# Will this change to a Trainium2 kernel pass its check?

The kernel runs 3 model parts in a row (nomic, lumina, bloom560) on the 8 cores of one Trainium2 chip. It is written with Tile and Bass and kept as a source tree under src/, which a build step joins into one file. The check builds it, runs it in the instruction-level simulator with the race detector on, and compares the outputs with a reference. The source before the change passes.

## The change

~~~diff
--- a/src/nomic/flow.py
+++ b/src/nomic/flow.py
@@ -37,8 +37,13 @@
         core.params.vector(f"n_{name}", core.ins[f"nomic_{name}"])
     l_in.vectors(core)
     core.params.load([*b_cache.vectors(core), *l_bound.gains(core)])
+def ping(core, exchange, name, marks):
+    i = ["decided", "valued", "atted", "mixed", "projected"].index(name)
+    for r in (1, 2, 4):
+        exchange.post(f"ping_{name}_{r}", lambda q, r=r: [(0, core.t["ping_dst"][16 * r:16 * r + 16, 8 * i:8 * i + 8], core.t["ping_src"][0:16, :])] if q == r else [], marks)
 def layer(core, exchange):
     pe, v, act = core.nc.tensor, core.nc.vector, core.nc.scalar
+    core.dve.by(v.memset(core.t["ping_src"][:, :], 0.0))
     core.warm(core.banks.slot[4], 12)
     core.ident_ready.wait(pe)
     prep.turn_x(core, core.banks.ring(5, 6, 7, 3))
@@ -87,6 +92,8 @@
     core.padded.wait(pe)
     fork = Fork(core, core.t["n_bound"]["flag"][:, :], [decided])
     free = [*core.now(), came.left]
+    ping(core, exchange, "decided", [decided])
+    ping(core, exchange, "valued", [core.pe.mark()])
     n_in.up(core, free)
     small(core)
     l_in.modulation(core, (0, 4))
@@ -95,12 +102,15 @@
     core.stream.quiet(arrived[-1])
     l_in.modulation(core, (8,))
     l_in.projections(core)
+    ping(core, exchange, "atted", [core.pe.mark()])
+    ping(core, exchange, "mixed", [arrived[2], arrived[3]])
     tiles = n_out.begin(core, arrived)
     core.params.turn(core.banks.slot[4])
     core.params.ready.wait(act)
     scond = l_mod.condition(core)
     core.pin_table()
     tiles = n_out.project(core, tiles, arrived)
+    ping(core, exchange, "projected", [core.pe.mark()])
     marks = n_out.normalize(core, tiles)
     came = n_out.send(core, exchange, marks)
     core.l_units = l_ffn.Units(core)
--- a/src/schedule.py
+++ b/src/schedule.py
@@ -34,6 +34,8 @@
     region = Region(core, LOW, W, (N_PREP, END))
     core.t["done"] = region.take("done", [1, 1], F32)
     region.take("zeros", [128, 512], BF16)
+    region.take("ping_src", [16, 8], F32)
+    region.take("ping_dst", [128, 40], F32)
     n_plan.place(core)
     l_plan.place(core, region)
     b_plan.place(core)
~~~

## Review

The diff adds a function ping that calls exchange.post with new names, and allocates ping_src and ping_dst through region.take. This look, from the call in the diff, asks where post is defined and which other places call it.

~~~text
$ grep -rnE 'def post|\.post\(|class Exchange|Exchange\(' src
src/bloom/out.py:16:    return exchange.post("b_oparts", parts_to_all(t["b_oparts"], B), [mark])
src/bloom/out.py:53:    return exchange.post("b_parts", to_first(lambda r: t["b_parts"][B * r:B * (r + 1), :], t["b_parts"][0:B, :]), [mark])
src/schedule.py:40:    exchange, done = Exchange(core), {}
src/common/exchange.py:65:class Exchange:
src/common/exchange.py:68:    def post(self, name, moves, after=(), only=None, left=None):
src/nomic/finish.py:27:    return exchange.post("n_y0", moves, marks)
src/nomic/attention.py:29:    return [exchange.post(f"n_mix{i}", m, [scaled[last]]) for i, (m, last) in enumerate(zip(pairs + singles, (1, 3, 4, 5)))]
src/nomic/ffn.py:43:    return exchange.post("n_rs_main", lambda r: [(r ^ 1, t["n_rs_main"][:, :], t["n_part_main"][:, :])], marks)
src/nomic/ffn.py:55:    return exchange.post("n_rs_rest", lambda r: [(r ^ 1, t["n_rs_rest"][:, :], t["n_part_rest"][REST:2 * REST, :])], marks)
src/nomic/out_proj.py:72:    return exchange.post("n_x1T", lambda r: [(r ^ 1, t["n_x1T"][:, 1, :, :], t["n_x1T"][:, 0, :, :])], marks[-2:])
src/nomic/prep.py:33:    return exchange.post("n_xT", lambda r: [(r ^ 1, xT[:, 1, :, :], xT[:, 0, :, :])], marks)
src/lumina/handover.py:26:    return exchange.post("l_xnT_pair", _moves(core, (1,)), ready), exchange.post("l_xnT_near", _moves(core, (2, 3)), ready)
src/lumina/handover.py:28:    return exchange.post("l_xnT_far", _moves(core, (4, 5)), [near[1].left]), exchange.post("l_xnT_last", _moves(core, (6, 7)))
src/lumina/mod.py:19:    return exchange.post("l_mod", moves, [mark])
src/lumina/finish.py:25:    core.stored.setdefault(f"l_y1{store}", []).append(exchange.post(f"l_y1{q}", moves, [mark], FAR, "l_y1"))
src/lumina/attention.py:28:    return [exchange.post(f"l_mix{i}", m, [scaled[last]]) for i, (m, last) in enumerate(zip(moves, (1, 3, 4, 5)))]
src/lumina/ffn.py:79:    return exchange.post("l_bparts", parts_to_all(t["l_bparts"], NEXT), [mark])
src/lumina/ffn.py:101:    return q, cols, exchange.post(f"l_rs{q}", lambda r: [(r ^ 1, t["l_rs"][:, cols], t["l_part"][:, cols])], [mark], NEAR, "l_rs")
src/lumina/out_proj.py:69:    came = exchange.post("l_h2T", lambda r: [(r ^ 1, t["l_h2T"][:, :, :], t["l_h2T_own"][:, :, :])], last)
src/lumina/out_proj.py:73:    return came, exchange.post("l_h2b", _from_first(t["l_h2b"][:, :, :], t["l_h2b_own"][:, :, :]), [narrow])
src/lumina/out_proj.py:83:    return exchange.post("l_x2b", _from_first(t["l_x2b"][:, :, :], t["l_x2b_own"][:, :, :]), [wide])
~~~

The grep showed post at src/common/exchange.py line 68 inside class Exchange at line 65, with callers in out.py, attention.py, ffn.py and others. This look, from that line, asks which semaphores and queues each post takes, and how after and marks order it.

~~~text
$ cat -n src/common/exchange.py | sed -n '1,80p'
1	from concourse import bass
2	from src.common.sems import Mark
3	from src.common.topology import RANKS, address, die, engine_masks, rank_of
4	ROWS = 4
5	def _ones(masks):
6	    return sum(bin(m).count("1") for m in masks)
7	def _start(ap):
8	    return ap.start_partition() if str(ap.space).endswith("SB") or "SBUF" in str(ap.space) else 0
9	def _pieces(dst, src, engine, engines):
10	    at = (_start(dst) or _start(src)) // ROWS
11	    runs = sorted(range(engine, src.shape[0] // ROWS, engines), key=lambda j: ((at + j) >> 4, (at + j) & 7))
12	    first = len(runs) * engine // 16 % len(runs)
13	    return [([src[ROWS * j:ROWS * (j + 1)]], dst[ROWS * j:ROWS * (j + 1)]) for j in runs[first:] + runs[:first]]
14	class Post:
15	    def __init__(self, count, left, moves, after, only):
16	        self.count, self.left, self.after, self.only = count, left, after, only
17	        self.moves = [moves(r) for r in range(RANKS)]
18	        self._spread(16)
19	        if not self._even():
20	            self._spread(min(_ones([m]) for masks in self.masks for m in masks))
21	            assert self._even(), (self.came, self.own)
22	        count.n += max(self.came)
23	        left.n += max(self.own)
24	        self.mark = Mark(count, count.n)
25	        self.mark.left = Mark(left, left.n)
26	    def _spread(self, most):
27	        self.masks = [engine_masks(r, [(m[0], m[2].shape[0] // ROWS) for m in self.moves[r]], most, self.only) for r in range(RANKS)]
28	        self.own = [_ones(masks) for masks in self.masks]
29	        self.came = [0] * RANKS
30	        for moves, masks in zip(self.moves, self.masks):
31	            for (to, _, _), mask in zip(moves, masks):
32	                self.came[to] += _ones([mask])
33	    def _even(self):
34	        return len(set(self.came) - {0}) == 1 and len(set(self.own) - {0}) == 1
35	    def emit(self, pool, arm):
36	        r = rank_of(arm)
37	        for m in self.after:
38	            pool.wait_ge(m.count.sem, m.n)
39	        batch = []
40	        for (to, dst, src), mask in sorted(zip(self.moves[r], self.masks[r]), key=lambda m: die(m[0][0]) == die(r)):
41	            pa = address(arm, to)
42	            to_core = dict(rid=pa.rid, pnc=pa.pnc, write_sem=self.count.sem)
43	            if len(self.moves[r]) > 1:
44	                batch.append(bass.RemoteDMATransfer(dma_engine_mask=mask, srcs=[src], dsts=[bass.Dst(dst, **to_core)]))
45	                continue
46	            engines = [e for e in range(16) if mask >> e & 1]
47	            for i, e in enumerate(engines):
48	                pieces = [(s, [bass.Dst(d, **to_core)]) for s, d in _pieces(dst, src, i, len(engines))]
49	                batch.append(bass.RemoteDMATransfer(dma_engine_mask=1 << e, pieces=pieces))
50	        if batch:
51	            pool.remote_dma_fused(batch, local_sem=self.left.sem)
52	        else:
53	            pool.sem_inc(self.left.sem, max(self.own))
54	        if not self.came[r]:
55	            pool.sem_inc(self.count.sem, max(self.came))
56	class Chore:
57	    def __init__(self, count, build, after):
58	        self.count, self.build, self.after = count, build, after
59	        count.n += 1
60	        self.mark = Mark(count, count.n)
61	    def emit(self, pool, arm):
62	        for m in self.after:
63	            pool.wait_ge(m.count.sem, m.n)
64	        self.build(pool).then_inc(self.count.sem, 1)
65	class Exchange:
66	    def __init__(self, core):
67	        self.core, self.items = core, []
68	    def post(self, name, moves, after=(), only=None, left=None):
69	        p = Post(self.core.count(name), self.core.count((left or name) + "_left"), moves, list(after), only)
70	        self.items.append(p)
71	        p.mark.own = p.after
72	        return p.mark
73	    def chore(self, build, after=()):
74	        c = Chore(self.core.pool, build, list(after))
75	        self.items.append(c)
76	        return c.mark
77	    def emit(self):
78	        pool = self.core.nc.gpsimd
79	        counts = {id(p.left): p.left for p in self.items if isinstance(p, Post)}
80	        for arm in pool.switch_core_id(n=256):
~~~

The same grep showed that src/schedule.py line 40 builds the Exchange, and the diff adds two region.take calls in that file. This look asks how the region is bounded, who is placed after it, and in which order the parts of the kernel run.

~~~text
$ cat -n src/schedule.py | sed -n '1,75p'
1	from concourse import mybir
2	from src.bloom import plan as b_plan
3	from src.common.arena import Region
4	from src.common.core import BF16, F32, Core
5	from src.common.exchange import Exchange
6	from src.common.layout import LOW, W
7	from src.common.stages import END, N_PREP
8	from src.lumina import flow as lumina
9	from src.lumina import plan as l_plan
10	from src.lumina.ffn import STORES
11	from src.nomic import flow as nomic
12	from src.nomic import plan as n_plan
13	from src.nomic.config import D, T
14	def finished(core, done):
15	    act, fin = core.nc.scalar, core.count("fin")
16	    for m in (core.pe.mark(), core.dve.mark(), core.pool.mark(), *(c.mark() for name, c in core.counts.items() if name.endswith("_left"))):
17	        m.wait(act)
18	    end = fin.by(act.activation(core.t["done"][:, :], core.c["eps1e-05"][0:1, :], mybir.ActivationFunctionType.Copy))
19	    stored = {"n_y0": [core.counts["n_y0"].mark()], **core.stored}
20	    for name, marks in stored.items():
21	        tensor = core.dram[name] if name in core.dram else core.t[name]
22	        for mark in marks:
23	            done.setdefault((mark.count.sem, mark.n), []).append(tensor[:, :])
24	    for count in (core.act, core.dve):
25	        done.setdefault((count.sem, count.n), [])
26	    others = [t[:] for t in core.arena.tensors if t is not core.t["b_out"]]
27	    done.setdefault((end.count.sem, end.n), []).extend([*others, core.banks.all[:, :]])
28	def run(tc, ins, outs):
29	    core = Core(tc, ins)
30	    nc = tc.nc
31	    core.dram["n_y0"] = nc.dram_tensor("n_y0", [T, D], BF16)
32	    for s, (_, n) in enumerate(STORES):
33	        core.dram[f"l_y1{s}"] = nc.dram_tensor(f"l_y1{s}", [1024, n], BF16)
34	    region = Region(core, LOW, W, (N_PREP, END))
35	    core.t["done"] = region.take("done", [1, 1], F32)
36	    region.take("zeros", [128, 512], BF16)
37	    n_plan.place(core)
38	    l_plan.place(core, region)
39	    b_plan.place(core)
40	    exchange, done = Exchange(core), {}
41	    with tc.tile_critical(name="layers", done=done):
42	        nomic.first(core, region)
43	        core.pid, core.dve_pid = nc.sync.partition_id(), nc.vector.partition_id()
44	        nomic.begin(core, region)
45	        lumina.layer(core, exchange, *nomic.layer(core, exchange))
46	        exchange.emit()
47	        finished(core, done)
48	    with tc.If(nc.partition_id() == 0):
49	        nc.sync.dma_start(out=outs[0][:, :], in_=core.dram["n_y0"][:, :], max_dma_last_dim=D)
50	        for s, (first, n) in enumerate(STORES):
51	            if s == len(STORES) - 1:
52	                nc.sync.dma_start(out=outs[2][:, :], in_=core.t["b_out"][:, :])
53	            nc.sync.dma_start(out=outs[1][:, first:first + n], in_=core.dram[f"l_y1{s}"][:, :])
~~~

Post.emit, lines 35-55, waits on each after mark on pool, sends with left.sem locally and count.sem remotely, and finished in schedule.py line 16 takes the marks of pe, dve and pool and, of core.counts, those whose names end in _left. The hazards named are: unwaited arrival counts of the pings at the end, pool order behind the new waits, ping_src memset order, region overlap, and the number of semaphores. What does the rest of Exchange.emit do?

~~~text
$ cat -n src/common/exchange.py | sed -n '76,110p'
76	        return c.mark
77	    def emit(self):
78	        pool = self.core.nc.gpsimd
79	        counts = {id(p.left): p.left for p in self.items if isinstance(p, Post)}
80	        for arm in pool.switch_core_id(n=256):
81	            for item in self.items:
82	                item.emit(pool, arm)
83	            for left in counts.values():
84	                pool.wait_ge(left.sem, left.n)
85	def to_first(dst, src):
86	    return lambda r: [(0, dst(r), src)] if r else []
87	def parts_to_all(parts, rows):
88	    return lambda r: [(r ^ s, parts[rows * s:rows * (s + 1), :], parts[0:rows, :]) for s in range(1, RANKS)]
~~~

The lines of src/schedule.py showed Region(core, LOW, W, (N_PREP, END)) and line 45 running nomic.layer before exchange.emit, but not the order inside the layer. From the diff's hunks, what stands before each ping in src/nomic/flow.py, and where does came come from?

~~~text
$ cat -n src/nomic/flow.py | sed -n '1,80p'
1	from src.bloom import cache as b_cache
2	from src.common import bound, consts
3	from src.common.fork import Fork
4	from src.common.params import Params
5	from src.common.rope import Rope
6	from src.lumina import attention as l_att
7	from src.lumina import bound as l_bound
8	from src.lumina import ffn as l_ffn
9	from src.lumina import fold as l_fold
10	from src.lumina import handover as l_hand
11	from src.lumina import inputs as l_in
12	from src.lumina import mod as l_mod
13	from src.lumina import prep as l_prep
14	from src.nomic import attention as n_att
15	from src.nomic import bound as n_bound
16	from src.nomic import ffn as n_ffn
17	from src.nomic import finish as n_fin
18	from src.nomic import inputs as n_in
19	from src.nomic import out_proj as n_out
20	from src.nomic import prep, qkv as n_qkv
21	from src.nomic.config import MAIN, REST, UNIT
22	def first(core, region):
23	    consts.identity(core, region)
24	    core.zeros_ready = core.dve.by(core.nc.vector.memset(core.t["zeros"][:, :], 0.0))
25	def begin(core, region):
26	    core.padded = n_att.surround(core)
27	    core.pin_table()
28	    consts.load(core, region, (1e-05, 1e-06), lambda: (n_in.early(core), n_in.projections(core), n_in.tables(core)))
29	    n_in.values(core)
30	    core.params = Params(core, region)
31	    core.t["n_bound"] = bound.place(region, "n_bound")
32	def bulk(core, came):
33	    core.stream.quiet(came)
34	    n_in.late(core)
35	def small(core):
36	    for name in ("g_a", "b_a"):
37	        core.params.vector(f"n_{name}", core.ins[f"nomic_{name}"])
38	    l_in.vectors(core)
39	    core.params.load([*b_cache.vectors(core), *l_bound.gains(core)])
40	def layer(core, exchange):
41	    pe, v, act = core.nc.tensor, core.nc.vector, core.nc.scalar
42	    core.warm(core.banks.slot[4], 12)
43	    core.ident_ready.wait(pe)
44	    prep.turn_x(core, core.banks.ring(5, 6, 7, 3))
45	    came = prep.share_x(core, exchange, [core.dve.mark(), core.act.mark()])
46	    n_qkv.gather_single(core)
47	    ready = [prep.tables(core, side) for side in range(2)]
48	    bulk(core, came)
49	    lengths = n_bound.Lengths(core, core.t["n_squares_at"], core.banks.slot[4])
50	    rope = Rope(core, core.t["n_rope_at"], UNIT, "halves", core.banks.ring(0, 1), core.banks.ring(2), lengths=lengths)
51	    kinds = {"k": n_qkv.keys_a, "q": n_qkv.queries_a, "s": n_qkv.single_b}
52	    jobs = [kinds[kind](core, int(chunk)) for kind, chunk in ("q0", "q1", "k0", "k1", "s0", "s1", "k2", "s2", "k3", "s3")]
53	    core.stream.need(pe, "w_q", "w_k")
54	    for m in came.own:
55	        m.wait(pe)
56	    rope.project(jobs[0])
57	    prep.turn_tables(core, core.banks.ring(2, 3), 0, ready[0])
58	    rope.project(jobs[1])
59	    core.cast()
60	    core.mark_all(pe, v)
61	    att = n_att.bound(core)
62	    vring, tiles = core.banks.ring(3, 5, 7), iter(range(10))
63	    for i, job in enumerate(jobs[2:]):
64	        if i == 4:
65	            came.wait(pe)
66	        if i == 0:
67	            lengths.sums(1)
68	        rope.run(job, 1)
69	        if i == 0:
70	            prep.turn_tables(core, core.banks.ring(6, 7), 1, ready[1])
71	            core.act.mark().wait(v)
72	        if i == 1:
73	            n_bound.stretch(core)
74	        if i % 2 == 0:
75	            n_qkv.value(core, vring, next(tiles))
76	        lengths.sums(1)
77	    n_qkv.value(core, vring, next(tiles))
78	    lengths.sums()
79	    longest = lengths.longest()
80	    turned = rope.flush()
~~~

Line 3 of src/schedule.py showed Region imported from src/common/arena.py, and the diff takes ping_src and ping_dst from it. This look asks how take chooses offsets and lifetimes, and how overlaps are excluded.

~~~text
$ cat -n src/common/arena.py | sed -n '1,80p'
1	from math import prod
2	from concourse import mybir
3	from src.common.layout import LOW
4	BASE, TOP = LOW, 229368
5	class Arena:
6	    def __init__(self, nc):
7	        assert nc.sbuf_base <= LOW, nc.sbuf_base
8	        self.nc, self.placed, self.tensors = nc, [], []
9	    def place(self, name, shape, dtype, offset, life):
10	        lo, hi = offset, offset + prod(shape[1:]) * mybir.dt.size(dtype)
11	        assert BASE <= lo and hi <= TOP, (name, lo, hi)
12	        first, last = life
13	        for other, lo2, hi2, first2, last2 in self.placed:
14	            assert hi <= lo2 or hi2 <= lo or last < first2 or last2 < first, f"{name} and {other} share bytes and stages"
15	        self.placed.append((name, lo, hi, first, last))
16	        self.tensors.append(self.nc.alloc_sbuf_tensor_at(name, shape, dtype, offset=offset))
17	        return self.tensors[-1]
18	class Region:
19	    def __init__(self, core, lo, hi, life):
20	        self.core, self.at, self.hi, self.life = core, lo, hi, life
21	    def take(self, name, shape, dtype, life=None):
22	        t = self.core.place(name, shape, dtype, self.at, life or self.life)
23	        self.at += -(-prod(shape[1:]) * mybir.dt.size(dtype) // 32) * 32
24	        assert self.at <= self.hi, f"{name} ends at {self.at}, the region at {self.hi}"
25	        return t
~~~

Region.take in src/common/arena.py lines 21-25 advances by rounded 32 bytes and asserts against hi; place asserts at lines 13-14 that no two tensors share both bytes and stages. Flow lines 40-80 did not reach the ping places. Continuing that read from the diff's hunks: what precedes each ping, and what are decided and arrived?

~~~text
$ cat -n src/nomic/flow.py | sed -n '80,145p'
80	    turned = rope.flush()
81	    n_qkv.value(core, vring, next(tiles))
82	    decided = n_bound.decide(core, core.banks.slot[6], [longest])
83	    for kt in tiles:
84	        valued = n_qkv.value(core, vring, kt)
85	    turned.wait(pe)
86	    came.left.wait(v)
87	    core.padded.wait(pe)
88	    fork = Fork(core, core.t["n_bound"]["flag"][:, :], [decided])
89	    free = [*core.now(), came.left]
90	    n_in.up(core, free)
91	    small(core)
92	    l_in.modulation(core, (0, 4))
93	    att.guard(fork, [])
94	    arrived = n_att.send(core, exchange, att.run(n_att.UNITS, [valued], on_dve=range(4)))
95	    core.stream.quiet(arrived[-1])
96	    l_in.modulation(core, (8,))
97	    l_in.projections(core)
98	    tiles = n_out.begin(core, arrived)
99	    core.params.turn(core.banks.slot[4])
100	    core.params.ready.wait(act)
101	    scond = l_mod.condition(core)
102	    core.pin_table()
103	    tiles = n_out.project(core, tiles, arrived)
104	    marks = n_out.normalize(core, tiles)
105	    came = n_out.send(core, exchange, marks)
106	    core.l_units = l_ffn.Units(core)
107	    x1 = n_out.natural(core)
108	    fold = l_fold.Fold(core)
109	    def modulate(bank):
110	        columns = bank.view[:, UNIT:]
111	        fold.came = l_mod.share(core, exchange, bank, columns, l_mod.matvec(core, columns, scond))
112	        core.stream.quiet(came)
113	        l_in.tables(core)
114	        core.stream.quiet(fold.came)
115	        n_in.down(core, free)
116	        core.l_units.fetch([("d", 0), ("d", 1), ("g", 1)], core.now())
117	    def between(m):
118	        fold.between(m)
119	        if m == 8:
120	            core.l_bounded = l_bound.stretch(core)
121	            core.l_bounded.wait(v)
122	            core.l_spread = l_prep.spread(core)
123	        if m == 10:
124	            l_prep.turn(core, core.banks.ring(0, 1), core.l_spread)
125	        if m == 11:
126	            core.l_bounded = l_bound.decide(core, core.banks.slot[2], core.l_bounded)
127	    hid = n_ffn.hidden(core, marks, came, modulate, between)
128	    b_cache.load_keys(core, [core.pe.mark()])
129	    fed = core.pe.mark()
130	    main_came = n_ffn.sibling(core, exchange, hid)
131	    core.stream.quiet(main_came)
132	    core.l_units.load(2, [fed])
133	    core.pin_table()
134	    x1.wait(pe)
135	    y_main = n_fin.normalize(core, 0, MAIN, "main", *n_ffn.own(core, "main", main_came))
136	    banks = core.banks.ring(0, 1, 2, 3)
137	    turned = [b_cache.turn(core, banks, 4, True)]
138	    xn = l_hand.normalize(core, y_main)
139	    rest_came = n_ffn.share_rests(core, exchange, n_ffn.rests(core))
140	    l_fold.biases(core)
141	    own = l_hand.turn(core, (core.banks.slot[4], core.banks.slot[5]), xn)
142	    near = l_hand.share_near(core, exchange, own)
143	    far = l_hand.share_far(core, exchange, near)
144	    l_fold.keep_biases(core)
145	    for i, two in enumerate((5, 6, 7, 3, 2, 1, 0)):
~~~

Exchange.post takes two counts per ping, one under its name and one under its name with _left (exchange.py line 69), so fifteen pings take thirty counts, and Region is bounded by LOW and W from src/common/layout.py; neither limit is printed yet. Where are counts and semaphores allocated, what are LOW and W, which takes share the region, and where is engine_masks defined?

~~~text
$ grep -rnE 'region\.take\(|\.take\(|^(LOW|W|[A-Z_, ]*LOW[A-Z_, ]*) *=|alloc_semaphore|semaphore|def count|class Count|class Mark|def engine_masks|N_PREP|^END|def mark\b|def now' src
src/bloom/norm.py:8:    ps = bank.take(pe)[:, 0:KD * B].rearrange("p (k b) -> p k b", b=B)
src/bloom/norm.py:17:    ps = bank.take(pe)[:, 0:KD * B]
src/bloom/plan.py:4:from src.common.stages import B_ATT, B_FFN, END, L_ATT, L_FFN, L_OUT, L_QKV, N_FIN, N_PREP
src/bloom/plan.py:7:    Region(core, KEYS, F1, (L_QKV, B_ATT)).take("b_KT", [128, B, PAST], BF16)
src/bloom/plan.py:8:    Region(core, P, P + 16384, (L_ATT, B_ATT)).take("b_V", [128, B, 2, 256], BF16)
src/bloom/plan.py:9:    Region(core, WO, WO + 18432, (N_FIN, N_FIN)).take("b_K", [128, B, 2, 256], BF16)
src/bloom/plan.py:10:    Region(core, P_WORK, P_WORK + 6144, (L_FFN, END)).take("b_wqkv", [128, 3, KD, 128], BF16)
src/bloom/plan.py:12:    a.take("b_wu", [128, KD, 128 * FT], BF16, (L_OUT, END))
src/bloom/plan.py:13:    a.take("b_scores", [128, PAST + 4], F32)
src/bloom/plan.py:14:    a.take("b_alibi", [128, PAST], F32)
src/bloom/plan.py:15:    a.take("b_P", [128, PAST + 4], BF16)
src/bloom/plan.py:16:    Region(core, F1, WO, (L_FFN, END)).take("b_wd", [128, FT, D], BF16)
src/bloom/plan.py:18:    c.take("b_parts", [128, D], BF16)
src/bloom/plan.py:19:    c.take("b_wo", [128, D], BF16)
src/bloom/plan.py:23:    r.life = (N_PREP, END)
src/bloom/plan.py:24:    r.take("b_vec", [128, len(VECTORS), KD], BF16)
src/bloom/plan.py:25:    s.take("b_xT", [128, KD, B], BF16)
src/bloom/plan.py:26:    s.take("b_x", [128, KD, B], F32)
src/bloom/plan.py:27:    s.take("b_c", [128, KD, B], F32)
src/bloom/plan.py:28:    s.take("b_sq", [128, KD, B], F32)
src/bloom/plan.py:29:    s.take("b_h", [128, KD, B], BF16)
src/bloom/plan.py:30:    s.take("b_mom", [128, 3, B], F32)
src/bloom/plan.py:31:    s.take("b_qkv", [128, 3, B], F32)
src/bloom/plan.py:32:    s.take("b_Q", [128, B, 32], BF16)
src/bloom/plan.py:33:    s.take("b_qk", [128, 4, 2, B], F32)
src/bloom/plan.py:34:    s.take("b_one", [128, 1], F32)
src/bloom/plan.py:35:    s.take("b_slope", [128, 2], BF16)
src/bloom/plan.py:36:    s.take("b_stat", [128, 8], F32)
src/bloom/plan.py:37:    s.take("b_diag", [128, 2, B], F32)
src/bloom/plan.py:38:    s.take("b_PT", [128, 4, 128], BF16)
src/bloom/plan.py:39:    s.take("b_mid", [128, 2, B], F32)
src/bloom/plan.py:40:    s.take("b_mixT", [128, B], BF16)
src/bloom/plan.py:41:    s.take("b_xlow", [128, KD, B], BF16)
src/bloom/plan.py:42:    s.take("b_cols", [128, len(VECTORS), KD], F32)
src/bloom/plan.py:43:    s.take("b_y", [128, KD, B], F32)
src/bloom/plan.py:44:    s.take("b_pre", [128, FT, B], F32)
src/bloom/plan.py:45:    s.take("b_hid", [128, FT, B], BF16)
src/bloom/plan.py:46:    s.take("b_bias", [1, D], BF16)
src/bloom/plan.py:47:    s.take("b_ones", [1, B], BF16)
src/bloom/plan.py:49:    e.take("b_out", [B, D], BF16)
(214 lines in all)
~~~

Flow lines 82-105 place pings after decided, valued, l_in.projections and n_out.project; lines 45 and 85-89 were read. The grep over src printed only part of 214 lines, so LOW, W, count and engine_masks stay unknown. From schedule.py line 4, src/common/core.py holds Core: how does core.count allocate a semaphore?

~~~text
$ cat -n src/common/core.py | sed -n '1,80p'
1	from concourse import mybir
2	from src.common.arena import Arena
3	from src.common.banks import Banks
4	from src.common.sems import Count
5	from src.common.stream import Stream
6	F32, BF16 = mybir.dt.float32, mybir.dt.bfloat16
7	class Core:
8	    def __init__(self, tc, ins):
9	        nc = self.nc = tc.nc
10	        Count.every.clear()
11	        self.tc, self.ins = tc, {name: tensor[:] for name, tensor in ins.items()}
12	        self.pe, self.act, self.dve = Count(tc, "pe"), Count(tc, "act"), Count(tc, "dve")
13	        self.arena = Arena(nc)
14	        self.banks = Banks(nc)
15	        self.pool = Count(tc, "pool")
16	        landed = {}
17	        self.stream, self.front = Stream(tc, nc.sync, "stream", 12, landed), Stream(tc, nc.scalar, "front", 12, landed)
18	        self.t, self.dram, self.counts, self.alu = {}, {}, {}, mybir.AluOpType
19	        self.gated = {}
20	        self.stored = {}
21	    def place(self, name, shape, dtype, offset, life):
22	        self.t[name] = self.arena.place(name, shape, dtype, offset, life)
23	        return self.t[name]
24	    def count(self, name):
25	        if name not in self.counts:
26	            self.counts[name] = Count(self.tc, name)
27	        return self.counts[name]
28	    def now(self):
29	        return [c.mark() for c in (self.pe, self.act, self.dve)]
30	    def mark_all(self, *engs):
31	        for m in self.now():
32	            for eng in engs:
33	                m.wait(eng)
34	    def warm(self, bank, n, columns=512):
35	        ps = bank.take(self.nc.tensor)
36	        self.zeros_ready.wait(self.nc.tensor)
37	        for _ in range(n):
38	            self.nc.tensor.matmul(ps[:, 0:columns], lhsT=self.t["zeros"][:, 0:128], rhs=self.t["zeros"][:, 0:columns], start=True, stop=True)
39	    def pin_table(self):
40	        self.nc.scalar.preload_act_table_set("natural_log_exp_and_others")
41	    def on_pool(self, inst):
42	        return self.pool.by(inst)
43	    def on_act(self, out, in_, func="Copy", after=(), **kw):
44	        for m in after:
45	            m.wait(self.nc.scalar)
46	        return self.act.by(self.nc.scalar.activation(out, in_, getattr(mybir.ActivationFunctionType, func), **kw))
~~~

The earlier grep was cut at 40 of 214 lines, so the bound of the region from src/schedule.py line 34 was not shown. Narrowed to takes on the name region and the definition lines of LOW and W and of engine_masks: what shares the region, and do the two added takes of 32 and 160 bytes fit?

~~~text
$ grep -rnE 'region\.take\(|Region\(core, LOW|\b(LOW|W)\b.* = |^ *return t$|f?or .* in .*take\(|def engine_masks|min\(most|most[,)]' src
src/schedule.py:34:    region = Region(core, LOW, W, (N_PREP, END))
src/schedule.py:35:    core.t["done"] = region.take("done", [1, 1], F32)
src/schedule.py:36:    region.take("zeros", [128, 512], BF16)
src/common/params.py:7:        self.rows = region.take("param_rows", [128, 128], BF16)
src/common/params.py:8:        self.cols = region.take("param_cols", [128, 128], F32)
src/common/params.py:9:        self.raw = region.take("param_raw", [128, 128], BF16)
src/common/arena.py:25:        return t
src/common/bound.py:7:    return dict(columns=region.take(f"{name}_columns", [128, 3], BF16), tops=region.take(f"{name}_tops", [1, 4], F32),
src/common/bound.py:8:                flag=region.take(f"{name}_flag", [1, 1], mybir.dt.int32))
src/common/consts.py:24:    tile = region.take(name, list(table.shape), F32)
src/common/consts.py:40:    ident = region.take("ident_bf16", [128, 128], BF16)
src/common/consts.py:46:    tile = region.take("const_bf16", list(staged.shape), BF16)
src/common/consts.py:50:    eps = region.take("const_eps", [128, len(epsilons)], F32)
src/common/rope.py:13:        self.raw = Ring(Slot(region.take(f"rope_raw{i}", [128, width], BF16)) for i in range(3))
src/common/rope.py:14:        self.part = Ring(Slot(region.take(f"rope_part{i}", [128, 2, width], BF16)) for i in range(2))
src/common/rope.py:17:            self.square = Ring(Slot(region.take(f"rope_sq{i}", [128, width], BF16)) for i in range(2))
src/common/rope.py:18:            self.inv = Ring(Slot((region.take(f"rope_ln{i}", [128, width], F32), region.take(f"rope_inv{i}", [128, width], BF16))) for i in range(2))
src/common/layout.py:1:LOW, W, A, F1, WO, F2, P, S, END = 16512, 26624, 70400, 101248, 109568, 146432, 169728, 226304, 229368
src/common/attention.py:20:        self.probs = Ring(Slot(region.take(f"{name}_p{i}", [128, 2, unit], BF16)) for i, region in enumerate(regions))
src/common/attention.py:21:        self.sums = Slot(sums_region.take(f"{name}_sums", [64, unit], F32))
src/common/exchange.py:26:    def _spread(self, most):
src/common/exchange.py:27:        self.masks = [engine_masks(r, [(m[0], m[2].shape[0] // ROWS) for m in self.moves[r]], most, self.only) for r in range(RANKS)]
src/common/norms.py:4:        self.raw = region.take(name + "_raw", [128, chunks, 6], F32)
src/common/norms.py:5:        self.mv = region.take(name + "_mv", [128, 2], F32)
src/common/norms.py:6:        self.rstd = region.take(name + "_rstd", [128, 2], F32)
src/common/topology.py:6:def engine_masks(rank, targets, most=16, only=None):
src/common/topology.py:11:        share = min(len(engines) // len(who), most) if who else 0
src/lumina/bound.py:7:    region.take("l_gains", [1, 2, E], BF16)
src/lumina/bound.py:8:    region.take("l_squares", [1, 2, E], F32)
src/lumina/bound.py:9:    region.take("l_lengths", [1, 2], F32)
~~~

src/common/layout.py line 1 gives LOW 16512 and W 26624, so the region is 10112 bytes; the takes seen do not give their whole sum, so the fit is open. core.count at lines 24-27 makes one Count per new name. From remote_dma_fused at exchange.py line 51: what do the libraries say of its limits, of semaphores left unwaited and of how many exist?

~~~text
$ grep -rnE 'def remote_dma_fused|def switch_core_id|[Oo]ut of semaphores|[Nn]o (free|more) semaphore|NUM_SEM|num_semaphores|MAX_SEM|sem.*(exhaust|unwaited|never waited|end of the kernel|kernel end|outstanding)|remote.*(in flight|outstanding|ring|at most|must|still)|(in flight|unfinished|pending).*(end|exit|finish)|256 semaphores' lib/concourse
(library or docs, not printed)
~~~

The search for limits printed nothing usable, so the limits of remote_dma_fused and the semaphore total stay open. The flow, schedule and exchange lines show no wait on a ping's count; only its left is waited at exchange.py lines 83-84 and schedule.py lines 16-17. Do the library files clear semaphores at the end, and what do they say of local_sem and unwaited increments?

~~~text
$ grep -rnE 'sem_clear|clear_sem|clear.*semaphore|semaphore.*clear|local_sem|free_sem|release_sem|out of sem|unwaited|never waited' lib/concourse
(library or docs, not printed)
~~~

The grep answered the clearing question: lib/concourse/tile_rust.pyi lines 735-737 describe a semaphore that a kernel takes for itself: the close of its context clears and frees it, unless a call of free_semaphores within a critical section has done so before. bass.py also names clears. Whether Count uses that call, whether local_sem covers the arrival and what the semaphore limit is were not shown. How does the unwaited arrival on the ping counts come out in the check?

## Verdict

1. The change adds five names times three ranks, fifteen posts to core 0, each with an arrival count and a left count (exchange.py line 69).
2. Bytes: rows 16r to 16r+15 and columns 8i to 8i+7 do not overlap. Arena lines 13-14 reject tensors that share both bytes and stages, and line 24 rejects overflow of the region. Whether the region of 26624-16512=10112 bytes still holds all its takes was not summed, so this is open.
3. ping_src: the memset precedes share_x, whose mark list has core.dve.mark() (flow line 45). That post likely stands ahead of the pings on pool and waits for that mark, so the reads are likely ordered.
4. Pool order: the pings wait for earlier PE marks, decided, or arrivals posted before them (flow line 94). No cycle was found; the code of those producers was not all read.
5. Left counts: exchange.py lines 83-84 and schedule.py lines 16-17 wait for them, but on the sender's side.
6. Arrival counts: on core 0 the remote write increments count.sem (exchange.py lines 42-48). Lines 54-55 add a local increment just on cores that receive nothing. The printed diff discards the marks returned by post, and finished waits on names ending in _left; done takes n_y0 and core.stored. Nothing printed orders core 0 after the arrivals of these fifteen posts.
7. By tile_rust.pyi lines 735-737 the close of the context clears such semaphores, unless a call of free_semaphores within a critical section has done so before. Count likely takes its semaphore there. The remote increment is then unordered with the clear. This risk weighs most. The semaphore limit stays open.

Forecast: semaphore race.

## The check

~~~text
tile_stack_nomic_lumina_bloom560.py: 54 modules, 2508 lines
E   concourse.bass_interp.WorkerRaceCondition: Worker process crashed during simulation: 1 (exit code 1)
E   Worker 1 raised bass_rust.SemaphoreRace: Pool (I-55500) clears semaphore 131:ping_decided_1 from 4 to 0 but is not ordered after these increments of it, which may then land after it:
E     core 1 (I-5763) (incremented it to 1)
E     core 1 (I-5763) (incremented it to 2)
E     core 1 (I-5763) (incremented it to 3)
E     core 1 (I-5763) (incremented it to 4)
1 failed
~~~

## Finding the cause

The run confirmed an unordered arrival: Pool clears semaphore 131, ping_decided_1, from 4 to 0 without order after four increments from core 1. src/common/core.py line 4 imports Count from src/common/sems.py, which was not read. How does a Count get its semaphore, and what does Mark.wait do on a given engine?

~~~text
$ cat -n src/common/sems.py | sed -n '1,60p'
1	class Mark:
2	    def __init__(self, count, n):
3	        self.count, self.n = count, n
4	    def wait(self, eng):
5	        self.count.wait(eng, self.n)
6	class Count:
7	    every = []
8	    def __init__(self, tc, name):
9	        self.name, self.sem, self.n, self.passed = name, tc.alloc_semaphore(name), 0, {}
10	        Count.every.append(self)
11	    def by(self, inst, step=1):
12	        inst.then_inc(self.sem, step)
13	        self.n += step
14	        return Mark(self, self.n)
15	    def mark(self):
16	        return Mark(self, self.n)
17	    def wait(self, eng, n):
18	        key = str(eng.engine)
19	        if n > self.passed.get(key, 0):
20	            eng.wait_ge(self.sem, n)
21	            self.passed[key] = n
22	class Slot:
23	    def __init__(self, view):
24	        self.view, self.owed = view, []
25	    def take(self, *engs):
26	        for mark in self.owed:
27	            for eng in engs:
28	                mark.wait(eng)
29	        return self.view
30	    def give(self, *marks):
31	        self.owed = list(marks)
32	class Ring:
33	    def __init__(self, slots):
34	        self.slots, self.turn = list(slots), 0
35	    def next(self):
36	        slot = self.slots[self.turn % len(self.slots)]
37	        self.turn += 1
38	        return slot
~~~

The same message says that Pool clears semaphore 131 unordered after increments from core 1. src/schedule.py lines 18-27 bind tensors to the end mark of the activation. This look asks whether tile_critical's done orders what follows, the clear included, after those marks.

~~~text
$ grep -rnE 'def tile_critical|done=|done:|kept semaphore|own protocol|cleared' lib/concourse/tile_rust.pyi
(library or docs, not printed)
~~~

The message names one of fifteen ping counts. This look asks which places in src mention ping and whether any other name of a count starts so.

~~~text
$ grep -rnE 'ping_|\.counts\b|core\.count\(' src
src/schedule.py:15:    act, fin = core.nc.scalar, core.count("fin")
src/schedule.py:16:    for m in (core.pe.mark(), core.dve.mark(), core.pool.mark(), *(c.mark() for name, c in core.counts.items() if name.endswith("_left"))):
src/schedule.py:19:    stored = {"n_y0": [core.counts["n_y0"].mark()], **core.stored}
src/schedule.py:37:    region.take("ping_src", [16, 8], F32)
src/schedule.py:38:    region.take("ping_dst", [128, 40], F32)
src/common/core.py:18:        self.t, self.dram, self.counts, self.alu = {}, {}, {}, mybir.AluOpType
src/common/core.py:25:        if name not in self.counts:
src/common/core.py:26:            self.counts[name] = Count(self.tc, name)
src/common/core.py:27:        return self.counts[name]
src/common/stream.py:5:        self.counts = [Count(tc, f"{name}{i}") for i in range(ring)]
src/common/stream.py:7:        count = self.counts[self.issued % len(self.counts)]
src/common/exchange.py:69:        p = Post(self.core.count(name), self.core.count((left or name) + "_left"), moves, list(after), only)
src/nomic/flow.py:43:        exchange.post(f"ping_{name}_{r}", lambda q, r=r: [(0, core.t["ping_dst"][16 * r:16 * r + 16, 8 * i:8 * i + 8], core.t["ping_src"][0:16, :])] if q == r else [], marks)
src/nomic/flow.py:46:    core.dve.by(v.memset(core.t["ping_src"][:, :], 0.0))
~~~

The src grep answered it: ping_ starts post names at flow.py line 43, and the printed list shows no other count beginning so; Mark.wait calls Count.wait, which issues wait_ge only for a level above the highest that it has already made this engine wait for (sems.py lines 17-21). The grep in lib/concourse/tile_rust.pyi pointed to line 849 for tile_critical. Does its text say that later instructions follow the done marks?

~~~text
$ cat -n lib/concourse/tile_rust.pyi | sed -n '849,915p'
(library or docs, not printed)
~~~

The clearing rule is still half printed: the earlier grep in lib/concourse/tile_rust.pyi pointed to lines 735-743 for semaphores of a kernel's own protocol. What do those lines require of a count before the context closes?

~~~text
$ cat -n lib/concourse/tile_rust.pyi | sed -n '730,756p'
(library or docs, not printed)
~~~

The stub lines 849-855 give just the signature of tile_critical, so they did not show that later instructions follow the done marks. Lines 734-737 show that the close of the context clears a semaphore from alloc_semaphore, which sems.py line 9 calls, unless a call of free_semaphores within a critical section has done so before. Does a wait on each ping count before the end mark order the clears after the arrivals?

The message names Pool clearing semaphore 131, ping_decided_1, from 4 to 0 on worker 1 without order after four increments from core 1. Count takes that semaphore with tc.alloc_semaphore (sems.py line 9); the close of the context clears it, unless a call of free_semaphores within a critical section has done so before. On core 0 the increments come with the remote writes (exchange.py line 42), and Post.emit adds no local one there (lines 54-55). The added function ping in flow.py line 43 drops the mark that post returns, so nothing waits for the arrival. Exchange.emit lines 83-84 and finished line 16 wait for left counts, which concern the sending side. The end mark, line 18, can therefore come before the arrival of any of the fifteen pings.

~~~diff
--- a/src/schedule.py
+++ b/src/schedule.py
@@ -13,7 +13,7 @@
 from src.nomic.config import D, T
 def finished(core, done):
     act, fin = core.nc.scalar, core.count("fin")
-    for m in (core.pe.mark(), core.dve.mark(), core.pool.mark(), *(c.mark() for name, c in core.counts.items() if name.endswith("_left"))):
+    for m in (core.pe.mark(), core.dve.mark(), core.pool.mark(), *(c.mark() for name, c in core.counts.items() if name.endswith("_left") or name.startswith("ping_"))):
         m.wait(act)
     end = fin.by(act.activation(core.t["done"][:, :], core.c["eps1e-05"][0:1, :], mybir.ActivationFunctionType.Copy))
     stored = {"n_y0": [core.counts["n_y0"].mark()], **core.stored}
~~~

The activation engine waits for each ping count at its full level before the end activation, and the final clear is likely ordered after that. The fifteen arrival counts should then raise no semaphore race, and the check is likely to pass with all pings kept.

~~~text
tile_stack_nomic_lumina_bloom560.py: 54 modules, 2508 lines
Relative error of output 0 in the simulator: 4.432e-03
Relative error of output 1 in the simulator: 5.051e-03
Relative error of output 2 in the simulator: 6.664e-03
1 passed
~~~

## Why

In src/nomic/flow.py, ping drops the mark that exchange.post returns, and before the patch no printed line makes core 0 wait for these arrivals. In src/common/exchange.py, Post.emit lets the remote write raise the arrival count, while Exchange.emit ends with waits on left counts. The first run raised SemaphoreRace on worker 1: Pool cleared ping_decided_1 from 4 to 0 without order after four increments from core 1. With the counts named ping_ added to the waits in finished, in src/schedule.py, the check passed. The message names one count, so the runs do not isolate the other fourteen.

In these runs, ping arrivals that core 0 did not wait for failed at the clear of one count, and the same pings held once the scalar engine waited for their counts ahead of the end mark.

Read before the verdict: src/common/exchange.py:1-80, src/schedule.py:1-75, src/common/exchange.py:76-110, src/nomic/flow.py:1-80, src/common/arena.py:1-80, src/nomic/flow.py:80-145, src/common/core.py:1-80.
